# Will this change to a Trainium2 kernel pass its check?

The kernel runs 3 model parts in a row (falcon3, mt5d, qwen306) on the 8 cores of one Trainium2 chip. It is written with Tile and Bass and kept as a source tree under src/, which a build step joins into one file. The check builds it, runs it in the instruction-level simulator with the race detector on, and compares the outputs with a reference. The source before the change passes.

## The change

~~~diff
--- a/src/common/env.py
+++ b/src/common/env.py
@@ -17,9 +17,10 @@
     def ds(self, start, n):
         return start if isinstance(start, Blank) else bass.ds(start, n)
     def ranks(self):
-        self.half_pe = self.nc.tensor.partition_id() % 2
         self.half_dve = self.nc.vector.partition_id() % 2
         self.pid_pool = self.nc.gpsimd.partition_id()
+    def rank_pe(self):
+        self.half_pe = self.nc.tensor.partition_id() % 2
     def play(self, cc, declared, play):
         self.exchanges = Exchanges(self, cc, declared)
         play(self)
--- a/src/common/gate.py
+++ b/src/common/gate.py
@@ -3,21 +3,26 @@
 ACT = mybir.ActivationFunctionType
 FLOOR = -44.0
 ROOT = 0.7978845608028654
-def silu_gate(env, out, g, u, t):
+def silu_gate(env, out, g, u, t, n):
     env.nc.vector.tensor_scalar(t, g, FLOOR, None, ALU.max)
-    _times_sigmoid(env, out, g, u, t)
-def gelu_gate(env, out, g, u, t, z):
+    yield 0, 0.2 + n / 900
+    yield from _times_sigmoid(env, out, g, u, t, n)
+def gelu_gate(env, out, g, u, t, z, n):
     nc = env.nc
     nc.scalar.activation(t, g, ACT.Square)
+    yield 0, 0.25 + n / 1200
     nc.vector.tensor_scalar(t, t, 2 * ROOT * 0.044715, 2 * ROOT, ALU.mult, ALU.add)
     nc.vector.tensor_tensor(z, t, g, ALU.mult)
     nc.vector.tensor_scalar(z, z, FLOOR, None, ALU.max)
-    _times_sigmoid(env, out, g, u, z)
-def _times_sigmoid(env, out, g, u, z):
+    yield 0, 0.6 + n / 400
+    yield from _times_sigmoid(env, out, g, u, z, n)
+def _times_sigmoid(env, out, g, u, z, n):
     nc = env.nc
     nc.scalar.activation(z, z, ACT.Exp, scale=-1.0)
     nc.scalar.activation(z, z, ACT.Ln, bias=env.sb["ones32"][:, 0:1])
     nc.scalar.activation(z, z, ACT.Exp, scale=-1.0)
+    yield 0, 0.75 + n / 400
     nc.vector.tensor_tensor(z, z, g, ALU.mult)
     nc.vector.tensor_tensor(out, z, u, ALU.mult)
+    yield 0, 0.4 + n / 450
 
--- a/src/common/norm.py
+++ b/src/common/norm.py
@@ -1,4 +1,5 @@
 from concourse import mybir
+from src.common.pe import cost
 ALU = mybir.AluOpType
 ACT = mybir.ActivationFunctionType
 AX = mybir.AxisListType
@@ -10,19 +11,17 @@
 def column_sums(env, out, parts):
     for i, part in enumerate(parts):
         env.nc.tensor.matmul(out, lhsT=env.sb["ones"][:], rhs=part, start=i == 0, stop=i == len(parts) - 1)
-def squares(env, x, sq):
-    env.nc.scalar.activation(sq, x, ACT.Square)
 def apply_norm(env, out, xg, r, K, T):
     env.nc.vector.tensor_tensor(out, xg, r.unsqueeze(1).to_broadcast([128, K, T]), ALU.mult)
-def squares_small(env, x, gain, K, T, tmp):
+def norm(env, out, x, gain, K, T, width, tmp, bank):
     nc = env.nc
-    nc.vector.tensor_tensor(tmp["sq"], x, x, ALU.mult)
-    nc.gpsimd.tensor_tensor(tmp["xg"], x, gain.unsqueeze(2).to_broadcast([128, K, T]), ALU.mult)
-    nc.vector.tensor_reduce(tmp["sums"], tmp["sq"].rearrange("p k t -> p t k"), AX.X, ALU.add)
-def norm_small(env, out, K, T, width, tmp, bank):
-    nc = env.nc
+    nc.scalar.activation(tmp["sq"], x, mybir.ActivationFunctionType.Square)
+    nc.vector.tensor_tensor(tmp["xg"], x, gain.unsqueeze(2).to_broadcast([128, K, T]), ALU.mult)
+    yield 0, 0.3 + K * T / 1200
     ps = env.ps.tile([128, T], F32, bank, "norm")
-    nc.tensor.matmul(ps[:], lhsT=env.sb["ones32"][:], rhs=tmp["sums"], start=True, stop=True)
+    column_sums(env, ps[:], [tmp["sq"][:, k, :] for k in range(K)])
     inv_rms(env, tmp["r"], ps[:], width)
-    nc.vector.tensor_tensor(out, tmp["xg"], tmp["r"].unsqueeze(1).to_broadcast([128, K, T]), ALU.mult)
+    yield cost(K, T), 0.65 + T / 600
+    apply_norm(env, out, tmp["xg"], tmp["r"], K, T)
+    yield 0, 0.25 + K * T / 900
 
--- a/src/common/softmax.py
+++ b/src/common/softmax.py
@@ -3,14 +3,19 @@
 ACT = mybir.ActivationFunctionType
 AX = mybir.AxisListType
 BIG = 3.0e38
-def softmax(nc, probs, scores, stats):
-    nc.vector.tensor_reduce(stats[:, 0:1], scores, AX.X, ALU.max, negate=True)
-    _finish(nc, probs, scores, stats, 1.0)
-def masked_softmax(nc, probs, scores, mask, negated, stats):
-    nc.vector.tensor_tensor_reduce(negated, scores, mask, -1.0, BIG, ALU.add, ALU.min, stats[:, 0:1])
-    _finish(nc, probs, negated, stats, -1.0)
-def _finish(nc, probs, scores, stats, sign):
+def softmax(env, probs, scores, stats, n):
+    env.nc.vector.tensor_reduce(stats[:, 0:1], scores, AX.X, ALU.max, negate=True)
+    yield 0, 0.2 + n / 900
+    yield from _finish(env, probs, scores, stats, 1.0, n)
+def masked_softmax(env, probs, scores, mask, negated, stats, n):
+    env.nc.vector.tensor_tensor_reduce(negated, scores, mask, -1.0, BIG, ALU.add, ALU.min, stats[:, 0:1])
+    yield 0, 0.3 + n / 900
+    yield from _finish(env, probs, negated, stats, -1.0, n)
+def _finish(env, probs, scores, stats, sign, n):
+    nc = env.nc
     nc.scalar.activation(probs, scores, ACT.Exp, bias=stats[:, 0:1], scale=sign, accum_out=stats[:, 1:2])
+    yield 0, 0.35 + n / 1200
     nc.vector.reciprocal(stats[:, 2:3], stats[:, 1:2])
     nc.vector.tensor_scalar(probs, probs, stats[:, 2:3], None, ALU.mult)
+    yield 0, 0.4 + n / 1500
 
--- a/src/common/weave.py
+++ b/src/common/weave.py
@@ -1,13 +1,19 @@
 class Weaver:
     def __init__(self, env):
-        self.env, self.now, self.step, self.events, self.log = env, 0.0, 0, {}, []
+        self.env, self.now, self.step, self.events, self.log, self.taken = env, 0.0, 0, {}, [], set()
     def signal(self, name, delay=0.0):
         assert name not in self.events, name
         self.events[name] = None
         self._raised.append((name, delay))
+    def unlock(self, name):
+        self.taken.remove(name)
+    def spawn(self, generator):
+        self._spawned.append(generator)
     def ready_at(self, task):
         at = task["at"]
-        if task["need"] is not None:
+        if task["need"] is not None and task["need"].startswith("lock:"):
+            at = float("inf") if task["need"][5:] in self.taken else at
+        elif task["need"] is not None:
             when = self.events.get(task["need"])
             at = float("inf") if when is None else max(at, when)
         return at
@@ -21,22 +27,27 @@
                 self.now = at
                 continue
             task = ready[0]
-            task["need"], self._raised = None, []
+            if task["need"] is not None and task["need"].startswith("lock:"):
+                self.taken.add(task["need"][5:])
+            task["need"], self._raised, self._spawned = None, [], []
             self.step += 1
             self.env.begin(self.step)
             begun = self.now
-            try:
-                said = next(task["gen"])
-            except StopIteration:
-                live.remove(task)
-                said = (0.0, 0.0)
+            said = next(task["gen"], None)
+            done = said is None
+            said = said or (0.0, 0.0)
             if isinstance(said, str):
                 task["need"] = said
             else:
                 self.now += said[0]
                 task["at"] = self.now + said[1]
+            place = next((i for i, t in enumerate(live) if t is task), 0)
+            for generator in self._spawned:
+                live.insert(place, dict(name=task["name"] + "+", gen=generator, at=self.now, need=None))
             for name, delay in self._raised:
                 self.events[name] = self.now + delay
+            if done:
+                live.remove(task)
             self.log.append((round(begun, 2), task["name"], said))
         return self.now
 
--- a/src/falcon3/attention.py
+++ b/src/falcon3/attention.py
@@ -9,8 +9,8 @@
     for e in range(2):
         nc.tensor.matmul(s[:], lhsT=sb["f_qk"][:, e, 0, rows], rhs=sb["f_qk"][:, e, 1, 0:keys], start=e == 0, stop=False)
     nc.tensor.matmul(s[:, rows], lhsT=sb["ident"][:], rhs=sb["f_mask"][:], start=False, stop=True)
-    softmax(nc, sb[f"f_p{h}"][:], s[:], sb["f_stat"][:, 4 + 4 * h : 7 + 4 * h])
-    yield 0.5, 1.7
+    yield 0.5, 0.2
+    yield from softmax(env, sb[f"f_p{h}"][:], s[:], sb["f_stat"][:, 4 + 4 * h : 7 + 4 * h], keys)
     pt = env.ps.tile([128, h + 1, 128], BF16, 6, "pt")
     for k in range(h + 1):
         transpose(env, pt[:, k, :], sb[f"f_p{h}"][:, k * 128 : (k + 1) * 128])
--- a/src/falcon3/ffn.py
+++ b/src/falcon3/ffn.py
@@ -12,50 +12,56 @@
     ps = env.ps.tile([128, c.H], F32, 2, "r")
     column_sums(env, ps[:], [x[:, core, 2 * c.H : 3 * c.H] for core in range(8)])
     inv_rms(env, r[:], ps[:], c.D)
-    for k in range(0, c.KT, 4):
-        src = x[:, k // 2 : k // 2 + 2, 0 : 2 * c.H].rearrange("p r (m t) -> p r m t", m=2)
-        out = sb[f"f_h{h}"][:, k : k + 4, :].rearrange("p (r m) t -> p r m t", m=2)
-        row = r[:].unsqueeze(1).unsqueeze(1).to_broadcast([128, 2, 2, c.H])
-        (nc.gpsimd if k == 12 else nc.vector).tensor_tensor(out, src, row, ALU.mult)
-    yield cost(8, c.H), 1.5
-def hidden(env, b, i):
+    yield cost(8, c.H), 0.9
+    for k in range(0, c.KT, 2):
+        src = x[:, k // 2, 0 : 2 * c.H].rearrange("p (m t) -> p m t", m=2)
+        row = r[:].unsqueeze(1).to_broadcast([128, 2, c.H])
+        (nc.gpsimd if k % 6 == 4 else nc.vector).tensor_tensor(sb[f"f_h{h}"][:, k : k + 2, :], src, row, ALU.mult)
+        yield 0, 0.4
+def hidden(env, b, i, grain):
     nc, sb = env.nc, env.sb
     x = sb[f"f_h{b.half}"][:, :, b.at : b.at + b.n]
     ps = env.ps.tile([128, 4, b.n], F32, b.banks[i % 2], "gu")
     for j in range(4):
         w, m = ("f_wg", "f_wu")[j // 2] + str(i // 2), (2 * i + j % 2) % 4
         cols = slice(m * 128, (m + 1) * 128)
-        mm_group(nc, ps[:, j, :], [(sb[f"{w}{k // 8}"][:, k % 8, cols], x[:, k, :]) for k in range(c.KT)])
-        if j < 3:
-            yield cost(c.KT, b.n), 0
-    silu_gate(env, sb[f"f_hid_{b.name}"][:, 2 * i : 2 * i + 2, :], ps[:, 0:2, :], ps[:, 2:4, :], sb[f"f_t_{b.name}"][:, i % 2])
-    yield cost(c.KT, b.n), 0
-def down(env, b, i):
+        for k in range(c.KT):
+            nc.tensor.matmul(ps[:, j, :], lhsT=sb[f"{w}{k // 8}"][:, k % 8, cols], rhs=x[:, k, :], start=k == 0, stop=k == c.KT - 1)
+            if (k + 1) % grain == 0:
+                yield cost(grain, b.n), 0
+    env.weaver.spawn(gate(env, b, i, ps))
+def gate(env, b, i, ps):
+    t = env.sb[f"f_t_{b.name}"][:, i % 2]
+    yield from silu_gate(env, env.sb[f"f_hid_{b.name}"][:, 2 * i : 2 * i + 2, :], ps[:, 0:2, :], ps[:, 2:4, :], t, 2 * b.n)
+    env.weaver.signal(f"hid_{b.name}{i}")
+def down(env, b, i, grain):
     nc, sb = env.nc, env.sb
     hid = sb[f"f_hid_{b.name}"]
     y = sb[f"f_y_{b.name}"][:].rearrange("p r (m t) -> p (r m) t", m=2)
     ps = env.ps.tile([128, 4, b.n], F32, b.banks[i % 2], "down")
     for j in range(4):
         mm_group(nc, ps[:, j, :], [(sb[f"f_wd{i}"][:, k, j * 128 : j * 128 + 128], hid[:, k, :]) for k in range(c.HT)])
-        if j % 2:
-            if j == 3:
-                (nc.vector.tensor_copy if i % 2 else nc.scalar.copy)(y[:, 4 * i : 4 * i + 4, :], ps[:])
-            yield cost(2 * c.HT, b.n), 0
-def block(env, b, after_tiles=None, after_hidden=None):
+        if j == 3:
+            (nc.vector.tensor_copy if i % 2 else nc.scalar.copy)(y[:, 4 * i : 4 * i + 4, :], ps[:])
+        yield cost(c.HT, b.n), 0
+def block(env, b, grain=16, after_tiles=None, after_hidden=None):
     if b.at == 0:
         yield f"x1{b.half}"
         yield from normed(env, b.half)
     for i in range(c.HT // 2):
         yield f"loaded:f_wu{i // 2}1"
-        yield from hidden(env, b, i)
+        if i >= 2:
+            yield f"hid_{b.name}{i - 2}"
+        yield from hidden(env, b, i, grain)
     if after_hidden:
         after_hidden(env)
     exchange.open(env, f"y0s_{b.name}", f"f_yall_{b.name}")
-    yield 0, 1.2
+    yield f"hid_{b.name}{c.HT // 2 - 1}"
     for i in range(4):
         yield f"loaded:f_wd{i}"
-        yield from down(env, b, i)
+        yield from down(env, b, i, grain)
         if b.name == "a" and i == 1:
+            yield 0, 0.3
             after_tiles(env)
     exchange.spread(env, f"y0s_{b.name}", env.sb[f"f_y_{b.name}"][:].rearrange("p r f -> p (r f)"))
     env.weaver.signal(f"y0s_{b.name}", 6.0)
--- a/src/falcon3/prep.py
+++ b/src/falcon3/prep.py
@@ -5,12 +5,13 @@
 from src.falcon3 import config as c
 ALU = mybir.AluOpType
 ACT = mybir.ActivationFunctionType
+def squares(env, i):
+    sb = env.sb
+    env.nc.scalar.activation(sb["f_junk"][:], sb[f"f_x{i}"][:], ACT.Square, accum_out=sb["f_stat"][:, 12 + i : 13 + i])
 def stats(env):
-    nc, sb = env.nc, env.sb
-    for i in range(4):
-        nc.scalar.activation(sb["f_junk"][:], sb[f"f_x{i}"][:], ACT.Square, accum_out=sb["f_stat"][:, 12 + i : 13 + i])
-    nc.vector.tensor_tensor(sb["f_stat"][:, 2:4], sb["f_stat"][:, 12:14], sb["f_stat"][:, 14:16], ALU.add)
-    inv_rms(env, sb["f_stat"][:, 0:2], sb["f_stat"][:, 2:4], c.D)
+    stat = env.sb["f_stat"]
+    env.nc.vector.tensor_tensor(stat[:, 2:4], stat[:, 12:14], stat[:, 14:16], ALU.add)
+    inv_rms(env, stat[:, 0:2], stat[:, 2:4], c.D)
 def tables(env):
     nc, sb = env.nc, env.sb
     cs = env.ps.tile([128, 2, c.T], BF16, 4, "cs")
--- a/src/falcon3/tasks.py
+++ b/src/falcon3/tasks.py
@@ -15,10 +15,14 @@
     acc = qkv.accumulators(env)
     prep.transposed(env, 0)
     prep.transposed(env, 1)
+    prep.squares(env, 0)
+    prep.squares(env, 1)
     qkv.project(env, acc, 0)
     prep.transposed(env, 2)
     qkv.project(env, acc, 1)
     prep.transposed(env, 3)
+    prep.squares(env, 2)
+    prep.squares(env, 3)
     prep.stats(env)
     qkv.project(env, acc, 2)
     prep.tables(env)
@@ -32,6 +36,7 @@
     yield 2.2, 0
     at = attention.attend(env, 0)
     yield next(at)
+    env.rank_pe()
     qkv.values(env, acc, 1)
     prep.own(env)
     gains.build(env, 7)
--- a/src/mt5d/attention.py
+++ b/src/mt5d/attention.py
@@ -1,21 +1,15 @@
 from concourse import mybir
 from src.common import exchange, gains
 from src.common.arena import BF16, F32
-from src.common.norm import apply_norm, column_sums, inv_rms, squares
+from src.common.norm import norm
 from src.common.pe import cost, mm_group, transpose
 from src.common.softmax import masked_softmax, softmax
 from src.mt5d import config as c
 ALU = mybir.AluOpType
 def normed(env, b, x, gain, bank):
-    sb, s = env.sb, b.name
-    squares(env, x, sb[f"m_sq_{s}"][:])
-    env.nc.vector.tensor_tensor(sb[f"m_xg_{s}"][:], x, gains.of(env, gain).unsqueeze(2).to_broadcast([128, c.K, b.n]), ALU.mult)
-    yield 0, 0.5 + 0.006 * b.n
-    ps = env.ps.tile([128, b.n], F32, bank, "norm")
-    column_sums(env, ps[:], [sb[f"m_sq_{s}"][:, k, :] for k in range(c.K)])
-    inv_rms(env, sb[f"m_r_{s}"][:], ps[:], c.D)
-    apply_norm(env, sb[f"m_h_{s}"][:], sb[f"m_xg_{s}"][:], sb[f"m_r_{s}"][:], c.K, b.n)
-    yield cost(c.K, b.n), 1.2 + 0.008 * b.n
+    tmp = {name: env.sb[f"m_{name}_{b.name}"][:] for name in ("sq", "xg", "r")}
+    out = env.sb[f"m_h_{b.name}"][:]
+    yield from banks_of(env, b, norm(env, out, x, gains.of(env, gain), c.K, b.n, c.D, tmp, bank))
 def query_groups(env, b, w, out):
     own = env.ds(env.half_pe * b.w, b.w) if b.split else slice(0, b.n)
     for m, at in enumerate(c.TILES):
@@ -47,6 +41,12 @@
         for x, y in zip(cuts, cuts[1:]):
             nc.tensor.matmul(flat[row : row + rows, x:y], lhsT=q, rhs=keys[at : at + 64, tile, x - lo : y - lo], start=True, stop=True)
     return s
+def banks_of(env, b, work):
+    if b.split:
+        yield "lock:ab"
+    yield from work
+    if b.split:
+        env.weaver.unlock("ab")
 def slot_rows(b):
     return [slice(0, 128), slice(64, 128)][: b.slots]
 def mixed(env, b, i, p, v, bank):
@@ -76,8 +76,11 @@
     env.weaver.signal(f"m{i}_{b.name}", 4.5)
     yield cost(n, 128) + cost(n, w2), 0
 def projected(env, b, i, w, x, out, bank):
+    yield f"m{i}_{b.name}"
+    yield from banks_of(env, b, project_mix(env, b, i, w, x, out, bank))
+    yield 0, 0.3 + 0.002 * b.n
+def project_mix(env, b, i, w, x, out, bank):
     nc, sb = env.nc, env.sb
-    yield f"m{i}_{b.name}"
     mix = sb[f"m_mixall{i}_{b.name}"][:].rearrange("p (g h) (m t) -> p g m h t", h=2, m=2)
     halves = 2 if b.split else 1
     for i, (lo, hi) in enumerate(b.groups):
@@ -88,9 +91,19 @@
             mm_group(nc, target, [(sb[f"{w}{m}"][:, g, cols], mix[:, g, m, 0:halves]) for m in range(2) for g in range(c.G)])
         nc.vector.tensor_tensor(out[:, lo:hi, :], y[:], x[:, lo:hi, :], ALU.add)
         yield cost(8 * (hi - lo), b.n), 0
-    yield 0, 0.3 + 0.002 * b.n
+def self_mix(env, b, bank):
+    nc, sb, s_ = env.nc, env.sb, b.name
+    yield project_self(env, b, bank), 0.6
+    s = scores(env, b, sb[b.keys_buf][:, :, 0 : b.keys], b.keys, bank)
+    yield 0.4, 0.2
+    neg, stat, p, mask = (sb[f"{name}_{s_}"] for name in ("m_neg", "m_stat", "m_ps", "m_mask"))
+    window = env.ds((1 - env.half_dve) * b.w, b.keys) if b.split else slice(0, b.keys)
+    for i, rows in enumerate(slot_rows(b)):
+        out, part = p[rows, i, 0 : b.keys], s[rows, i, :]
+        yield from masked_softmax(env, out, part, mask[rows, window], neg[rows, i, :], stat[rows, i, :], b.keys)
+    yield from mixed(env, b, 0, p, [sb[v][:] for v in b.values], bank)
 def self_attention(env, b, bank):
-    nc, sb, s_ = env.nc, env.sb, b.name
+    sb, s_ = env.sb, b.name
     exchange.open(env, f"m0_{s_}", f"m_mixall0_{s_}")
     if b.split:
         x0 = sb[b.x0][:, 0:3, :].rearrange("p r (m t) -> p (r m) t", m=2)
@@ -98,32 +111,28 @@
         x0 = sb[b.x0][:]
     yield from normed(env, b, x0, "mt5d_g_a", bank)
     yield "loaded:m_wv"
-    yield project_self(env, b, bank), 0.6
-    s = scores(env, b, sb[b.keys_buf][:, :, 0 : b.keys], b.keys, bank)
-    neg, stat, p, mask = (sb[f"{name}_{s_}"] for name in ("m_neg", "m_stat", "m_ps", "m_mask"))
-    window = env.ds((1 - env.half_dve) * b.w, b.keys) if b.split else slice(0, b.keys)
-    for i, rows in enumerate(slot_rows(b)):
-        masked_softmax(nc, p[rows, i, 0 : b.keys], s[rows, i, :], mask[rows, window], neg[rows, i, :], stat[rows, i, :])
-    yield 0.5, 1.4 + 0.6 * b.slots
-    yield from mixed(env, b, 0, p, [sb[v][:] for v in b.values], bank)
+    yield from banks_of(env, b, self_mix(env, b, bank))
     yield "loaded:m_wo1"
     yield from projected(env, b, 0, "m_wo", x0, sb[f"m_x1_{s_}"][:], bank)
-def cross_attention(env, b, bank):
+def cross_mix(env, b, bank):
     nc, sb, s_ = env.nc, env.sb, b.name
-    exchange.open(env, f"m1_{s_}", f"m_mixall1_{s_}")
-    yield from normed(env, b, sb[f"m_x1_{s_}"][:], "mt5d_g_c", bank)
-    yield "loaded:m_wcq"
     ps = env.ps.tile([128, 2, b.w], F32, bank, "q")
     query_groups(env, b, "m_wcq", ps)
     take_queries(env, b, ps[:])
     yield cost(12, b.w), 0.4
-    yield "memory"
     s = scores(env, b, sb["m_kc"], c.S, bank)
+    yield 0.7 + 0.7 * b.slots, 0.2
     stat, p = sb[f"m_stat_{s_}"], sb[f"m_pc_{s_}"]
     for i, rows in enumerate(slot_rows(b)):
-        softmax(nc, p[rows, i, :], s[rows, i, :], stat[rows, 2 + i, :])
-    yield 1.0 + 0.3 * b.slots, 1.0 + 1.5 * b.slots
+        yield from softmax(env, p[rows, i, :], s[rows, i, :], stat[rows, 2 + i, :], c.S)
     yield from mixed(env, b, 1, p, [sb["m_vc"][:, k, :] for k in range(c.SK)], bank)
+def cross_attention(env, b, bank):
+    sb, s_ = env.sb, b.name
+    exchange.open(env, f"m1_{s_}", f"m_mixall1_{s_}")
+    yield from normed(env, b, sb[f"m_x1_{s_}"][:], "mt5d_g_c", bank)
+    yield "loaded:m_wcq"
+    yield "memory"
+    yield from banks_of(env, b, cross_mix(env, b, bank))
     yield "loaded:m_wco1"
     yield from projected(env, b, 1, "m_wco", sb[f"m_x1_{s_}"], sb[f"m_x2_{s_}"][:], bank)
 
--- a/src/mt5d/ffn.py
+++ b/src/mt5d/ffn.py
@@ -5,20 +5,22 @@
 from src.common.gate import gelu_gate
 from src.common.pe import cost, mm_group, transpose
 from src.mt5d import config as c
-from src.mt5d.attention import normed
+from src.mt5d.attention import banks_of, normed
 ALU = mybir.AluOpType
 def shares(env, b, bank):
+    sb, s = env.sb, b.name
+    yield from normed(env, b, sb[f"m_x2_{s}"][:], "mt5d_g_m", bank)
+    yield "loaded:m_wd"
+    yield from banks_of(env, b, sums(env, b, bank))
+def sums(env, b, bank):
     nc, sb, s = env.nc, env.sb, b.name
-    yield from normed(env, b, sb[f"m_x2_{s}"][:], "mt5d_g_m", bank)
-    yield "loaded:m_wu"
     gu = env.ps.tile([128, 4, b.n], F32, bank, "gu")
     for m in range(4):
         w, cols = sb["m_wg" if m < 2 else "m_wu"], slice((m % 2) * 128, (m % 2) * 128 + 128)
         mm_group(nc, gu[:, m, :], [(w[:, k, cols], sb[f"m_h_{s}"][:, k, :]) for k in range(c.K)])
     t, z = sb[f"m_t_{s}"][:], sb[f"m_z_{s}"][:]
-    gelu_gate(env, sb[f"m_hid_{s}"][:], gu[:, 0:2, :], gu[:, 2:4, :], t, z)
-    yield cost(24, b.n), 2.4 + 0.008 * b.n
-    yield "loaded:m_wd"
+    yield cost(24, b.n), 0.2
+    yield from gelu_gate(env, sb[f"m_hid_{s}"][:], gu[:, 0:2, :], gu[:, 2:4, :], t, z, 2 * b.n)
     hid, out = sb[f"m_hid_{s}"], sb[f"m_y_{s}"][:].rearrange("p r (k t) -> p k r t", k=c.K)
     for i, (lo, hi) in enumerate(b.groups):
         y = env.ps.tile([128, hi - lo, b.n], F32, bank + 1 + i if b.split else bank, "y")
@@ -33,27 +35,33 @@
             flat = sb[f"m_y_{s}"][:].rearrange("p r k -> p (r k)").rearrange("p (k t) -> p k t", k=c.K)
             nc.vector.scalar_tensor_tensor(flat, sb[f"m_x2_{s}"][:], 0.125, y[:], ALU.mult, ALU.add)
     yield cost(12, b.n), 0
+def add_shares(env, b, bank):
+    nc, sb, s = env.nc, env.sb, b.name
+    y = sum8(env, sb[f"m_yall_{s}"], 128, c.K * b.part, bank, "y1")
+    nc.vector.tensor_copy(sb[f"m_y1_{s}"][:], y[:])
+    exchange.gather(env, f"m3_{s}", sb[f"m_y1_{s}"][:])
+    env.weaver.signal(f"m3_{s}", 4.5)
+    yield cost(8, c.K * b.part), 0
+def store(env, b, bank):
+    nc, sb, s = env.nc, env.sb, b.name
+    nat = env.ps.tile([b.n, c.K, 128], BF16, bank, "nat")
+    for k in range(c.K):
+        transpose(env, nat[:, k, :], sb[f"m_y1t_{s}"][:, k].rearrange("p r t -> p (r t)"))
+    out = sb[f"m_y1n_{s}"]
+    nc.vector.tensor_copy(out[:, 0:384], nat[:, 0:3, :].rearrange("p k n -> p (k n)"))
+    nc.scalar.copy(out[:, 384:768], nat[:, 3:6, :].rearrange("p k n -> p (k n)"))
+    nc.sync.dma_start(out=env.outs[1][b.t0 : b.t0 + b.n, :], in_=out[:])
+    yield cost(6, 128), 0
 def output(env, b, bank):
     nc, sb, s = env.nc, env.sb, b.name
     exchange.spread(env, f"m2_{s}", sb[f"m_y_{s}"][:].rearrange("p r f -> p (r f)"))
     env.weaver.signal(f"m2_{s}", 4.5)
     exchange.open(env, f"m3_{s}", f"m_y1all_{s}")
     yield f"m2_{s}"
-    y = sum8(env, sb[f"m_yall_{s}"], 128, c.K * b.part, bank, "y1")
-    nc.vector.tensor_copy(sb[f"m_y1_{s}"][:], y[:])
-    exchange.gather(env, f"m3_{s}", sb[f"m_y1_{s}"][:])
-    env.weaver.signal(f"m3_{s}", 4.5)
-    yield cost(8, c.K * b.part), 0
+    yield from banks_of(env, b, add_shares(env, b, bank))
     yield f"m3_{s}"
     tiles = sb[f"m_y1t_{s}"]
     nc.gpsimd.tensor_copy(tiles[:], sb[f"m_y1all_{s}"][:].rearrange("p r (k t) -> p k r t", k=c.K))
     yield 0, 1.0
-    nat = env.ps.tile([b.n, c.K, 128], BF16, bank, "nat")
-    for k in range(c.K):
-        transpose(env, nat[:, k, :], tiles[:, k].rearrange("p r t -> p (r t)"))
-    out = sb[f"m_y1n_{s}"]
-    nc.vector.tensor_copy(out[:, 0:384], nat[:, 0:3, :].rearrange("p k n -> p (k n)"))
-    nc.scalar.copy(out[:, 384:768], nat[:, 3:6, :].rearrange("p k n -> p (k n)"))
-    nc.sync.dma_start(out=env.outs[1][b.t0 : b.t0 + b.n, :], in_=out[:])
-    yield cost(6, 128), 0
+    yield from banks_of(env, b, store(env, b, bank))
 
--- a/src/qwen306/attention.py
+++ b/src/qwen306/attention.py
@@ -1,17 +1,15 @@
 from concourse import mybir
 from src.common import gains
 from src.common.arena import BF16, F32
-from src.common.norm import inv_rms, norm_small, squares_small
+from src.common.norm import inv_rms, norm
 from src.common.pe import cost, mm_group, transpose
 from src.common.softmax import softmax
 from src.qwen306 import config as c
 ALU = mybir.AluOpType
 ACT = mybir.ActivationFunctionType
 def normed(env, x, gain, bank):
-    tmp = {name: env.sb["q_" + name][:] for name in ("sq", "sums", "r", "xg")}
-    squares_small(env, x, gains.of(env, gain), c.K, c.B, tmp)
-    norm_small(env, env.sb["q_h"][:], c.K, c.B, c.D, tmp, bank)
-    yield 0.4, 2.0
+    tmp = {name: env.sb["q_" + name][:] for name in ("sq", "xg", "r")}
+    yield from norm(env, env.sb["q_h"][:], x, gains.of(env, gain), c.K, c.B, c.D, tmp, bank)
 def project(env, bank):
     nc, sb = env.nc, env.sb
     yield "loaded:q_wv"
@@ -48,8 +46,8 @@
     new = s[:, c.PAST : c.COLS]
     nc.tensor.matmul(new, lhsT=sb["q_qf"][:].rearrange("p c n -> p (c n)"), rhs=sb["q_kx"][:], start=True, stop=False)
     nc.tensor.matmul(new, lhsT=sb["q_maskT"][:], rhs=sb["ident"][0 : c.B, 0 : c.B], start=False, stop=True)
-    softmax(nc, sb["q_p"][:], s[:, 0 : c.COLS], sb["q_stat"][:])
-    yield 2.4, 2.2
+    yield 2.4, 0.2
+    yield from softmax(env, sb["q_p"][:], s[:, 0 : c.COLS], sb["q_stat"][:], c.COLS)
     yield "loaded:q_v1"
     pt = env.ps.tile([128, 5, 128], BF16, bank, "pt")
     for k in range(5):
--- a/src/qwen306/blocks.py
+++ b/src/qwen306/blocks.py
@@ -28,8 +28,8 @@
     for m in range(6):
         w, cols = sb["q_wg" if m < 3 else "q_wu"], slice((m % 3) * 128, (m % 3) * 128 + 128)
         mm_group(nc, gu[:, m, :], [(w[:, k, cols], sb["q_h"][:, k, :]) for k in range(c.K)])
-    silu_gate(env, sb["q_hid"][:], gu[:, 0:3, :], gu[:, 3:6, :], sb["q_th"][:])
-    yield cost(48, c.B), 1.6
+    yield cost(48, c.B), 0.2
+    yield from silu_gate(env, sb["q_hid"][:], gu[:, 0:3, :], gu[:, 3:6, :], sb["q_th"][:], 48)
     yield "loaded:q_wd"
     yield from shared_sum(env, 1, sb["q_y2"][:], sb["q_wd"], sb["q_hid"], c.KH, sb["q_x1"][:], bank)
 def output(env, bank):
--- a/src/qwen306/plan.py
+++ b/src/qwen306/plan.py
@@ -22,9 +22,8 @@
         Buf("q_maskT", [c.B, 128], BF16),
         Buf("q_x", [128, c.K, c.B], BF16),
         Buf("q_h", [128, c.K, c.B], BF16),
-        Buf("q_sq", [128, c.K, c.B], F32),
+        Buf("q_sq", [128, c.K, c.B], BF16),
         Buf("q_xg", [128, c.K, c.B], F32),
-        Buf("q_sums", [128, c.B], F32),
         Buf("q_r", [128, c.B], F32),
         Buf("q_r3", [128, 48], F32),
         Buf("q_sq3", [128, 48], F32),
--- a/src/schedule.py
+++ b/src/schedule.py
@@ -20,8 +20,8 @@
 def gate_qwen(env):
     env.stream.open("qwen")
 def ffns(env):
-    yield from ffn.block(env, f.BLOCKS[1])
-    yield from ffn.block(env, f.BLOCKS[2], after_hidden=gate_qwen)
+    yield from ffn.block(env, f.BLOCKS[1], grain=8)
+    yield from ffn.block(env, f.BLOCKS[2], grain=8, after_hidden=gate_qwen)
 def first_block(env):
     exchange.open(env, "s0", "m_firstall")
     yield from ffn.block(env, f.BLOCKS[0], after_tiles=m_tasks.send_first)
~~~

## Review

The change splits norms, gates and softmaxes into yielding generators, adds locks to the Weaver and moves tensor partition_id. The diff also touches src/schedule.py. Which tasks run with which banks, and in which order does the schedule weave them?

~~~text
$ cat -n src/schedule.py | sed -n '1,58p'
1	from src.common import consts, env as environment, exchange, gains
2	from src.falcon3 import config as f
3	from src.falcon3 import ffn, output
4	from src.falcon3 import plan as f_plan
5	from src.falcon3 import tasks as f_tasks
6	from src.mt5d import config as m
7	from src.mt5d import memory, prepare
8	from src.mt5d import plan as m_plan
9	from src.mt5d import tasks as m_tasks
10	from src.qwen306 import cache
11	from src.qwen306 import plan as q_plan
12	from src.qwen306 import tasks as q_tasks
13	DECLARED = ("f_mixall0", "f_mixall1", "f_xall0", "f_xall1")
14	def all_bufs():
15	    return consts.bufs() + gains.bufs() + f_plan.bufs() + m_plan.bufs() + q_plan.bufs()
16	def early(env):
17	    for b in m.BLOCKS.values():
18	        prepare.mask(env, b)
19	    cache.prepare(env)
20	def gate_qwen(env):
21	    env.stream.open("qwen")
22	def ffns(env):
23	    yield from ffn.block(env, f.BLOCKS[1])
24	    yield from ffn.block(env, f.BLOCKS[2], after_hidden=gate_qwen)
25	def first_block(env):
26	    exchange.open(env, "s0", "m_firstall")
27	    yield from ffn.block(env, f.BLOCKS[0], after_tiles=m_tasks.send_first)
28	def outputs(env, b):
29	    yield from output.reduce(env, b)
30	    yield from output.store(env, b)
31	def play(env):
32	    f_plan.loads(env)
33	    m_plan.loads(env)
34	    q_plan.loads(env)
35	    a, b, c = f.BLOCKS
36	    env.weaver.run([
37	        ("front", f_tasks.front(env, early)),
38	        ("project0", f_tasks.project(env, 0)),
39	        ("ffn_a", first_block(env)),
40	        ("project1", f_tasks.project(env, 1)),
41	        ("short", m_tasks.short(env, 6)),
42	        ("qwen306", q_tasks.chain(env, 6)),
43	        ("memory", memory.task(env, 2)),
44	        ("ffns", ffns(env)),
45	        ("keys", q_keys(env)),
46	        ("y0_a", outputs(env, a)),
47	        ("y0_b", outputs(env, b)),
48	        ("block_a", m_tasks.block(env, m.BLOCKS["a"], 3)),
49	        ("block_b", m_tasks.block(env, m.BLOCKS["b"], 3)),
50	        ("y0_c", outputs(env, c)),
51	    ])
52	def q_keys(env):
53	    yield "loaded:m_wd"
54	    cache.rope_matrix(env)
55	    yield from cache.keys(env, 2)
56	def run(tc, ins, outs):
57	    with tc.manual_schedule():
58	        environment.perform(tc, ins, outs, all_bufs(), DECLARED, play)
~~~

The diff's files import from src/common/arena.py. How does it place SBUF buffers and PSUM tiles?

~~~text
$ cat -n src/common/arena.py | sed -n '1,53p'
1	from concourse import mybir
2	SBUF_BYTES = 207 * 1024
3	BANK = 2048
4	F32, BF16 = mybir.dt.float32, mybir.dt.bfloat16
5	WIDTH = {F32: 4, BF16: 2}
6	class Buf:
7	    def __init__(self, name, shape, dtype):
8	        self.name, self.shape, self.dtype = name, list(shape), dtype
9	        size = WIDTH[dtype]
10	        for n in shape[1:]:
11	            size *= n
12	        self.bytes = -(-size // 32) * 32
13	        self.offset = self.first = self.last = self.since = self.until = self.margin = None
14	def solve(bufs, slack=0.0):
15	    placed = []
16	    def apart(a, b):
17	        first, then = (a, b) if a.last < b.first else (b, a)
18	        return first.last < then.first and (not slack or first.until + slack * first.margin <= then.since)
19	    for b in sorted(bufs, key=lambda b: (-b.bytes, b.first)):
20	        at = 0
21	        for o in sorted((o for o in placed if not apart(o, b)), key=lambda o: o.offset):
22	            if at + b.bytes <= o.offset:
23	                break
24	            at = max(at, o.offset + o.bytes)
25	        b.offset = at
26	        placed.append(b)
27	    return max(b.offset + b.bytes for b in placed)
28	def place(bufs, spans, clock, lent, loaded):
29	    used = [b for b in bufs if b.name in spans]
30	    for b in used:
31	        b.first, b.last = spans[b.name]
32	        b.since, b.until = clock[b.first], clock[b.last]
33	        b.margin = 15.0 if b.name in lent else 3.0
34	        if b.name in loaded:
35	            b.margin = 0.0
36	    for slack in (1.0, 0.8, 0.6, 0.4, 0.2, 0.0):
37	        if solve(used, slack) <= SBUF_BYTES:
38	            return {b.name: b for b in used}
39	    raise AssertionError(f"SBUF plan needs {solve(used)} of {SBUF_BYTES} bytes")
40	class Arena:
41	    def __init__(self, pool, plan):
42	        self.pool, self.plan, self.tiles = pool, plan, {}
43	    def __getitem__(self, name):
44	        if name not in self.tiles:
45	            b = self.plan[name]
46	            self.tiles[name] = self.pool.tile(b.shape, b.dtype, name=name, offset=b.offset)
47	        return self.tiles[name]
48	class Banks:
49	    def __init__(self, pool):
50	        self.pool, self.count = pool, 0
51	    def tile(self, shape, dtype, bank, name="ps"):
52	        self.count += 1
53	        return self.pool.tile(list(shape), dtype, name=f"{name}_{self.count}", offset=bank * BANK)
~~~

The change adds locks to the Weaver in src/common/weave.py. What does the run loop do with tasks, needs and signals before the change?

~~~text
$ cat -n src/common/weave.py | sed -n '1,41p'
1	class Weaver:
2	    def __init__(self, env):
3	        self.env, self.now, self.step, self.events, self.log = env, 0.0, 0, {}, []
4	    def signal(self, name, delay=0.0):
5	        assert name not in self.events, name
6	        self.events[name] = None
7	        self._raised.append((name, delay))
8	    def ready_at(self, task):
9	        at = task["at"]
10	        if task["need"] is not None:
11	            when = self.events.get(task["need"])
12	            at = float("inf") if when is None else max(at, when)
13	        return at
14	    def run(self, tasks):
15	        live = [dict(name=name, gen=gen, at=0.0, need=None) for name, gen in tasks]
16	        while live:
17	            ready = [t for t in live if self.ready_at(t) <= self.now]
18	            if not ready:
19	                at = min(self.ready_at(t) for t in live)
20	                assert at < float("inf"), f"tasks wait for ever: {[(t['name'], t['need']) for t in live]}"
21	                self.now = at
22	                continue
23	            task = ready[0]
24	            task["need"], self._raised = None, []
25	            self.step += 1
26	            self.env.begin(self.step)
27	            begun = self.now
28	            try:
29	                said = next(task["gen"])
30	            except StopIteration:
31	                live.remove(task)
32	                said = (0.0, 0.0)
33	            if isinstance(said, str):
34	                task["need"] = said
35	            else:
36	                self.now += said[0]
37	                task["at"] = self.now + said[1]
38	            for name, delay in self._raised:
39	                self.events[name] = self.now + delay
40	            self.log.append((round(begun, 2), task["name"], said))
41	        return self.now
~~~

Those lines show the run loop taking the first ready task in list order, SBUF placed by spans, and bank 6 given to both short and qwen306. What do the mt5d blocks do with banks before the change?

~~~text
$ cat -n src/mt5d/attention.py | sed -n '1,80p'
1	from concourse import mybir
2	from src.common import exchange, gains
3	from src.common.arena import BF16, F32
4	from src.common.norm import apply_norm, column_sums, inv_rms, squares
5	from src.common.pe import cost, mm_group, transpose
6	from src.common.softmax import masked_softmax, softmax
7	from src.mt5d import config as c
8	ALU = mybir.AluOpType
9	def normed(env, b, x, gain, bank):
10	    sb, s = env.sb, b.name
11	    squares(env, x, sb[f"m_sq_{s}"][:])
12	    env.nc.vector.tensor_tensor(sb[f"m_xg_{s}"][:], x, gains.of(env, gain).unsqueeze(2).to_broadcast([128, c.K, b.n]), ALU.mult)
13	    yield 0, 0.5 + 0.006 * b.n
14	    ps = env.ps.tile([128, b.n], F32, bank, "norm")
15	    column_sums(env, ps[:], [sb[f"m_sq_{s}"][:, k, :] for k in range(c.K)])
16	    inv_rms(env, sb[f"m_r_{s}"][:], ps[:], c.D)
17	    apply_norm(env, sb[f"m_h_{s}"][:], sb[f"m_xg_{s}"][:], sb[f"m_r_{s}"][:], c.K, b.n)
18	    yield cost(c.K, b.n), 1.2 + 0.008 * b.n
19	def query_groups(env, b, w, out):
20	    own = env.ds(env.half_pe * b.w, b.w) if b.split else slice(0, b.n)
21	    for m, at in enumerate(c.TILES):
22	        mm_group(env.nc, out[:, m, :], [(env.sb[w][:, k, at : at + 128], env.sb[f"m_h_{b.name}"][:, k, own]) for k in range(c.K)])
23	def take_queries(env, b, ps):
24	    env.nc.vector.tensor_scalar(env.sb[f"m_q_{b.name}"][:, :, 0 : b.w], ps, c.SCALE, None, ALU.mult)
25	def project_self(env, b, bank):
26	    nc, sb = env.nc, env.sb
27	    h = sb[f"m_h_{b.name}"]
28	    ps = env.ps.tile([128, 512], F32, bank, "qk")
29	    q = ps[:, 0 : 2 * b.w].rearrange("p (m t) -> p m t", m=2)
30	    k = ps[:, 128 : 128 + 2 * b.n].rearrange("p (m t) -> p m t", m=2)
31	    query_groups(env, b, "m_wq", q)
32	    for m, at in enumerate(c.TILES):
33	        mm_group(nc, k[:, m, :], [(sb["m_wk"][:, j, at : at + 128], h[:, j, :]) for j in range(c.K)])
34	    pv = env.ps.tile([b.n, c.HW], F32, bank + 1, "v")
35	    mm_group(nc, pv[:], [(h[:, j, :], sb["m_wv"][:, j, :]) for j in range(c.K)])
36	    take_queries(env, b, q)
37	    nc.scalar.copy(sb[b.keys_buf][:, :, b.t0 : b.t0 + b.n], k)
38	    nc.vector.tensor_copy(sb[f"m_v_{b.name}"][0 : b.n, :], pv[:])
39	    return cost(12, b.w) + cost(12, b.n) + cost(6, c.HW)
40	def scores(env, b, keys, n, bank):
41	    nc, sb = env.nc, env.sb
42	    s = env.ps.tile([128, b.slots, n], F32, bank, "s")
43	    flat = s[:].rearrange("p s n -> p (s n)")
44	    for (tile, at), (slot, row, rows) in zip(c.HEADS, b.rows):
45	        q, lo, hi = sb[f"m_q_{b.name}"][at : at + 64, tile, 0:rows], slot * n, (slot + 1) * n
46	        cuts = [lo] + [x for x in range(512, 2049, 512) if lo < x < hi] + [hi]
47	        for x, y in zip(cuts, cuts[1:]):
48	            nc.tensor.matmul(flat[row : row + rows, x:y], lhsT=q, rhs=keys[at : at + 64, tile, x - lo : y - lo], start=True, stop=True)
49	    return s
50	def slot_rows(b):
51	    return [slice(0, 128), slice(64, 128)][: b.slots]
52	def mixed(env, b, i, p, v, bank):
53	    nc, sb = env.nc, env.sb
54	    n = len(v)
55	    total = b.slots * n
56	    pt = env.ps.tile([128, total, 128], BF16, bank, "pt")
57	    for slot in range(b.slots):
58	        for k in range(n):
59	            transpose(env, pt[:, slot * n + k, :], p[:, slot, k * 128 : (k + 1) * 128])
60	    ptb = sb[f"m_pt_{b.name}"]
61	    cut = (total + 1) // 2
62	    nc.vector.tensor_copy(ptb[:, 0:cut, :], pt[:, 0:cut, :])
63	    if cut < total:
64	        nc.scalar.copy(ptb[:, cut:total, :], pt[:, cut:total, :])
65	    yield 0.2 + 0.06 * total, 0.4 + 0.08 * cut
66	    mix = env.ps.tile([128, 128 + 64], F32, bank + 1, "mix")
67	    second = slice(64, 128) if b.slots == 2 else slice(96, 128)
68	    at2, w2 = (b.slots - 1) * n, second.stop - second.start
69	    mm_group(nc, mix[:, 0:128], [(v[k][:, 0:128], ptb[:, k, :]) for k in range(n)])
70	    mm_group(nc, mix[:, 128 : 128 + w2], [(v[k][:, 64:192], ptb[:, at2 + k, second]) for k in range(n)])
71	    out = sb[f"m_mix{i}_{b.name}"]
72	    nc.vector.tensor_copy(out[0:64, 0, :], mix[0:64, 0 : b.w])
73	    nc.scalar.copy(out[64:128, 0, :], mix[64:128, 64 : 64 + b.w])
74	    nc.vector.tensor_copy(out[64:128, 1, :], mix[64:128, 128 : 128 + b.w])
75	    exchange.gather(env, f"m{i}_{b.name}", out[:].rearrange("p m t -> p (m t)"))
76	    env.weaver.signal(f"m{i}_{b.name}", 4.5)
77	    yield cost(n, 128) + cost(n, w2), 0
78	def projected(env, b, i, w, x, out, bank):
79	    nc, sb = env.nc, env.sb
80	    yield f"m{i}_{b.name}"
~~~

The schedule lines showed banks 6 and 3 passed to m_tasks. How do short and block order themselves against each other and against other tasks?

~~~text
$ cat -n src/mt5d/tasks.py | sed -n '1,34p'
1	from concourse import mybir
2	from src.common import exchange
3	from src.common.exchange import sum8
4	from src.mt5d import attention, ffn, prepare
5	from src.mt5d import config as c
6	ALU = mybir.AluOpType
7	def block(env, b, bank):
8	    prepare.zeros(env, b)
9	    yield f"y0g_{b.name}"
10	    yield from attention.self_attention(env, b, bank)
11	    yield from attention.cross_attention(env, b, bank)
12	    exchange.open(env, f"m2_{b.name}", f"m_yall_{b.name}")
13	    yield from ffn.shares(env, b, bank)
14	    yield from ffn.output(env, b, bank)
15	def send_first(env):
16	    y = env.sb["f_y_a"][:].rearrange("p r (m t) -> p (r m) t", m=2)
17	    env.nc.vector.tensor_copy(env.sb["m_first"][:].rearrange("p (k t) -> p k t", k=c.K), y[:, 0 : c.K, 0:16])
18	    exchange.gather(env, "s0", env.sb["m_first"][:])
19	    env.weaver.signal("s0", 5.0)
20	def short(env, bank):
21	    nc, sb, b = env.nc, env.sb, c.BLOCKS["s"]
22	    prepare.zeros(env, b)
23	    yield "s0"
24	    total = sum8(env, sb["m_firstall"], 128, 96, bank, "x0")
25	    first = sb["f_xall0"][:, 0:3, 384:416].rearrange("p r (m t) -> p r m t", m=2)
26	    x0 = sb["m_x0_s"][:].rearrange("p (r m) t -> p r m t", m=2)
27	    nc.vector.tensor_tensor(x0, total[:].rearrange("p (r m t) -> p r m t", r=3, m=2), first, ALU.add)
28	    yield 0.4, 0.3
29	    yield from attention.self_attention(env, b, bank)
30	    yield from attention.cross_attention(env, b, bank)
31	    exchange.open(env, "m2_s", "m_yall_s")
32	    yield from ffn.shares(env, b, bank)
33	    exchange.gather(env, "m2_s", sb["m_y_s"][:].rearrange("p r k -> p (r k)"))
34	    env.weaver.signal("m2_s", 4.5)
~~~

The schedule lines showed qwen306 on bank 6 next to short. What does the qwen chain wait for before it takes bank 6?

~~~text
$ cat -n src/qwen306/tasks.py | sed -n '1,25p'
1	from concourse import mybir
2	from src.common import exchange
3	from src.common.exchange import sum8
4	from src.qwen306 import attention, blocks
5	from src.qwen306 import config as c
6	ALU = mybir.AluOpType
7	def take(env, bank):
8	    nc, sb = env.nc, env.sb
9	    total = sum8(env, sb["m_yall_s"], 128, 96, bank, "y1")[:].rearrange("p (k t) -> p k t", k=6)
10	    nc.vector.tensor_copy(sb["q_x"][:, 0:6, :], total)
11	    nc.scalar.copy(sb["q_x"][:, 6:8, :], total[:, 0:2, :])
12	    yield 0.5, 0.3
13	def chain(env, bank):
14	    yield "m2_s"
15	    yield from take(env, bank)
16	    exchange.open(env, "q0", "q_recv0")
17	    yield from attention.normed(env, env.sb["q_x"][:], "qwen306_g_a", bank)
18	    yield from attention.project(env, bank)
19	    yield "keys"
20	    yield from attention.attend(env, bank)
21	    exchange.open(env, "q1", "q_recv1")
22	    yield "loaded:q_wo"
23	    yield from blocks.shared_sum(env, 0, env.sb["q_x1"][:], env.sb["q_wo"], env.sb["q_mix"], c.G, env.sb["q_x"][:], bank)
24	    yield from blocks.ffn(env, bank)
25	    yield from blocks.output(env, bank)
~~~

The change rewrites hidden, down and block in src/falcon3/ffn.py with spawned gates. What did the old block order between the gate's reads and the next tile of the same bank?

~~~text
$ cat -n src/falcon3/ffn.py | sed -n '1,61p'
1	from concourse import mybir
2	from src.common import exchange
3	from src.common.arena import F32
4	from src.common.gate import silu_gate
5	from src.common.norm import column_sums, inv_rms
6	from src.common.pe import cost, mm_group
7	from src.falcon3 import config as c
8	ALU = mybir.AluOpType
9	def normed(env, h):
10	    nc, sb = env.nc, env.sb
11	    x, r = sb[f"f_xall{h}"], sb[f"f_r{h}"]
12	    ps = env.ps.tile([128, c.H], F32, 2, "r")
13	    column_sums(env, ps[:], [x[:, core, 2 * c.H : 3 * c.H] for core in range(8)])
14	    inv_rms(env, r[:], ps[:], c.D)
15	    for k in range(0, c.KT, 4):
16	        src = x[:, k // 2 : k // 2 + 2, 0 : 2 * c.H].rearrange("p r (m t) -> p r m t", m=2)
17	        out = sb[f"f_h{h}"][:, k : k + 4, :].rearrange("p (r m) t -> p r m t", m=2)
18	        row = r[:].unsqueeze(1).unsqueeze(1).to_broadcast([128, 2, 2, c.H])
19	        (nc.gpsimd if k == 12 else nc.vector).tensor_tensor(out, src, row, ALU.mult)
20	    yield cost(8, c.H), 1.5
21	def hidden(env, b, i):
22	    nc, sb = env.nc, env.sb
23	    x = sb[f"f_h{b.half}"][:, :, b.at : b.at + b.n]
24	    ps = env.ps.tile([128, 4, b.n], F32, b.banks[i % 2], "gu")
25	    for j in range(4):
26	        w, m = ("f_wg", "f_wu")[j // 2] + str(i // 2), (2 * i + j % 2) % 4
27	        cols = slice(m * 128, (m + 1) * 128)
28	        mm_group(nc, ps[:, j, :], [(sb[f"{w}{k // 8}"][:, k % 8, cols], x[:, k, :]) for k in range(c.KT)])
29	        if j < 3:
30	            yield cost(c.KT, b.n), 0
31	    silu_gate(env, sb[f"f_hid_{b.name}"][:, 2 * i : 2 * i + 2, :], ps[:, 0:2, :], ps[:, 2:4, :], sb[f"f_t_{b.name}"][:, i % 2])
32	    yield cost(c.KT, b.n), 0
33	def down(env, b, i):
34	    nc, sb = env.nc, env.sb
35	    hid = sb[f"f_hid_{b.name}"]
36	    y = sb[f"f_y_{b.name}"][:].rearrange("p r (m t) -> p (r m) t", m=2)
37	    ps = env.ps.tile([128, 4, b.n], F32, b.banks[i % 2], "down")
38	    for j in range(4):
39	        mm_group(nc, ps[:, j, :], [(sb[f"f_wd{i}"][:, k, j * 128 : j * 128 + 128], hid[:, k, :]) for k in range(c.HT)])
40	        if j % 2:
41	            if j == 3:
42	                (nc.vector.tensor_copy if i % 2 else nc.scalar.copy)(y[:, 4 * i : 4 * i + 4, :], ps[:])
43	            yield cost(2 * c.HT, b.n), 0
44	def block(env, b, after_tiles=None, after_hidden=None):
45	    if b.at == 0:
46	        yield f"x1{b.half}"
47	        yield from normed(env, b.half)
48	    for i in range(c.HT // 2):
49	        yield f"loaded:f_wu{i // 2}1"
50	        yield from hidden(env, b, i)
51	    if after_hidden:
52	        after_hidden(env)
53	    exchange.open(env, f"y0s_{b.name}", f"f_yall_{b.name}")
54	    yield 0, 1.2
55	    for i in range(4):
56	        yield f"loaded:f_wd{i}"
57	        yield from down(env, b, i)
58	        if b.name == "a" and i == 1:
59	            after_tiles(env)
60	    exchange.spread(env, f"y0s_{b.name}", env.sb[f"f_y_{b.name}"][:].rearrange("p r f -> p (r f)"))
61	    env.weaver.signal(f"y0s_{b.name}", 6.0)
~~~

The block names a, b and c of falcon3 carry banks and offsets. What are the banks, sizes, halves and tile counts in the falcon3 configuration?

~~~text
$ cat -n src/falcon3/config.py | sed -n '1,15p'
1	T, D, HEAD, FFN = 256, 2048, 256, 8192
2	H = 128
3	OWN = D // 8
4	OWN_FFN = FFN // 8
5	KT = D // 128
6	HT = OWN_FFN // 128
7	CHUNK = 512
8	ROOT_SCALE = 0.25
9	FIRST = 16
10	SEND = (2 * H + H + 2 * FIRST, 2 * H + H)
11	class Block:
12	    def __init__(self, name, t0, n, banks):
13	        self.name, self.t0, self.n, self.banks = name, t0, n, banks
14	        self.half, self.at = t0 // H, t0 % H
15	BLOCKS = (Block("a", 0, 128, (3, 4)), Block("b", 128, 64, (0, 1)), Block("c", 192, 64, (0, 1)))
~~~

The new locks stand only where b.split is set. Which mt5d blocks are split, and what slots, groups, parts and keys do they have?

~~~text
$ cat -n src/mt5d/config.py | sed -n '1,25p'
1	D, HEAD, FFN, S = 768, 64, 2048, 640
2	K = D // 128
3	G = 4
4	HW = 192
5	TILES = (0, 64)
6	HEADS = ((0, 0), (0, 64), (1, 64))
7	OWN_FFN = FFN // 8
8	SCALE = 0.125
9	SK = S // 128
10	class Block:
11	    def __init__(self, name, t0, n, w, x0, keys_buf):
12	        self.name, self.t0, self.n, self.w, self.x0, self.keys_buf = name, t0, n, w, x0, keys_buf
13	        self.keys = t0 + n
14	        self.split = w < n
15	        self.slots = 1 + (w == 64)
16	        self.rows = ((0, 0, 64), (0, 64, 64), (1, 64, 64)) if w == 64 else ((0, 0, 64), (0, 64, 32), (0, 96, 32))
17	        self.values = ["m_v_" + name] if t0 == 0 else ["m_v_a", "m_v_" + name]
18	        self.pad = 128 * len(self.values)
19	        self.part = n // 8
20	        self.groups = ((0, 4), (4, 6)) if self.split else ((0, 6),)
21	BLOCKS = {
22	    "s": Block("s", 0, 16, 16, "m_x0_s", "m_k_s"),
23	    "a": Block("a", 0, 128, 64, "f_y0all_a", "m_k"),
24	    "b": Block("b", 128, 64, 32, "f_y0all_b", "m_k"),
25	}
~~~

The diff hides the middle of src/mt5d/ffn.py. Do the lines of shares between the gate and the last yield contain a string yield that the ab lock would now cover?

~~~text
$ cat -n src/mt5d/ffn.py | sed -n '8,58p'
8	from src.mt5d.attention import normed
9	ALU = mybir.AluOpType
10	def shares(env, b, bank):
11	    nc, sb, s = env.nc, env.sb, b.name
12	    yield from normed(env, b, sb[f"m_x2_{s}"][:], "mt5d_g_m", bank)
13	    yield "loaded:m_wu"
14	    gu = env.ps.tile([128, 4, b.n], F32, bank, "gu")
15	    for m in range(4):
16	        w, cols = sb["m_wg" if m < 2 else "m_wu"], slice((m % 2) * 128, (m % 2) * 128 + 128)
17	        mm_group(nc, gu[:, m, :], [(w[:, k, cols], sb[f"m_h_{s}"][:, k, :]) for k in range(c.K)])
18	    t, z = sb[f"m_t_{s}"][:], sb[f"m_z_{s}"][:]
19	    gelu_gate(env, sb[f"m_hid_{s}"][:], gu[:, 0:2, :], gu[:, 2:4, :], t, z)
20	    yield cost(24, b.n), 2.4 + 0.008 * b.n
21	    yield "loaded:m_wd"
22	    hid, out = sb[f"m_hid_{s}"], sb[f"m_y_{s}"][:].rearrange("p r (k t) -> p k r t", k=c.K)
23	    for i, (lo, hi) in enumerate(b.groups):
24	        y = env.ps.tile([128, hi - lo, b.n], F32, bank + 1 + i if b.split else bank, "y")
25	        for d in range(lo, hi):
26	            cols = slice(d * 128, (d + 1) * 128)
27	            mm_group(nc, y[:, d - lo, :], [(sb["m_wd"][:, k, cols], hid[:, k, :]) for k in range(2)])
28	        if b.split:
29	            for d in range(lo, hi):
30	                x2, ps = (v.rearrange("p (r t) -> p r t", r=8) for v in (sb[f"m_x2_{s}"][:, d, :], y[:, d - lo, :]))
31	                nc.vector.scalar_tensor_tensor(out[:, d], x2, 0.125, ps, ALU.mult, ALU.add)
32	        else:
33	            flat = sb[f"m_y_{s}"][:].rearrange("p r k -> p (r k)").rearrange("p (k t) -> p k t", k=c.K)
34	            nc.vector.scalar_tensor_tensor(flat, sb[f"m_x2_{s}"][:], 0.125, y[:], ALU.mult, ALU.add)
35	    yield cost(12, b.n), 0
36	def output(env, b, bank):
37	    nc, sb, s = env.nc, env.sb, b.name
38	    exchange.spread(env, f"m2_{s}", sb[f"m_y_{s}"][:].rearrange("p r f -> p (r f)"))
39	    env.weaver.signal(f"m2_{s}", 4.5)
40	    exchange.open(env, f"m3_{s}", f"m_y1all_{s}")
41	    yield f"m2_{s}"
42	    y = sum8(env, sb[f"m_yall_{s}"], 128, c.K * b.part, bank, "y1")
43	    nc.vector.tensor_copy(sb[f"m_y1_{s}"][:], y[:])
44	    exchange.gather(env, f"m3_{s}", sb[f"m_y1_{s}"][:])
45	    env.weaver.signal(f"m3_{s}", 4.5)
46	    yield cost(8, c.K * b.part), 0
47	    yield f"m3_{s}"
48	    tiles = sb[f"m_y1t_{s}"]
49	    nc.gpsimd.tensor_copy(tiles[:], sb[f"m_y1all_{s}"][:].rearrange("p r (k t) -> p k r t", k=c.K))
50	    yield 0, 1.0
51	    nat = env.ps.tile([b.n, c.K, 128], BF16, bank, "nat")
52	    for k in range(c.K):
53	        transpose(env, nat[:, k, :], tiles[:, k].rearrange("p r t -> p (r t)"))
54	    out = sb[f"m_y1n_{s}"]
55	    nc.vector.tensor_copy(out[:, 0:384], nat[:, 0:3, :].rearrange("p k n -> p (k n)"))
56	    nc.scalar.copy(out[:, 384:768], nat[:, 3:6, :].rearrange("p k n -> p (k n)"))
57	    nc.sync.dma_start(out=env.outs[1][b.t0 : b.t0 + b.n, :], in_=out[:])
58	    yield cost(6, 128), 0
~~~

shares holds m_wd's string yield that the diff moves out of the lock. Which callers of the changed functions remain?

~~~text
$ grep -rnE 'squares|norm_small|q_sums|(gelu|silu)_gate\(|softmax\(|raise |half_pe|"(m_(sq|xg|r|h)_|ones|q_sq|q_xg)|def .*\(.*(tree|node|module|source)' src
src/qwen306/plan.py:25:        Buf("q_sq", [128, c.K, c.B], F32),
src/qwen306/plan.py:26:        Buf("q_xg", [128, c.K, c.B], F32),
src/qwen306/plan.py:27:        Buf("q_sums", [128, c.B], F32),
src/qwen306/plan.py:30:        Buf("q_sq3", [128, 48], F32),
src/qwen306/attention.py:4:from src.common.norm import inv_rms, norm_small, squares_small
src/qwen306/attention.py:12:    squares_small(env, x, gains.of(env, gain), c.K, c.B, tmp)
src/qwen306/attention.py:13:    norm_small(env, env.sb["q_h"][:], c.K, c.B, c.D, tmp, bank)
src/qwen306/attention.py:22:    nc.scalar.activation(sb["q_sq3"][:], ps[:, 0:48], ACT.Square)
src/qwen306/attention.py:26:    nc.tensor.matmul(sums[:], lhsT=sb["ones32"][:], rhs=sb["q_sq3"][:], start=True, stop=True)
src/qwen306/attention.py:51:    softmax(nc, sb["q_p"][:], s[:, 0 : c.COLS], sb["q_stat"][:])
src/qwen306/blocks.py:31:    silu_gate(env, sb["q_hid"][:], gu[:, 0:3, :], gu[:, 3:6, :], sb["q_th"][:])
src/common/norm.py:12:        env.nc.tensor.matmul(out, lhsT=env.sb["ones"][:], rhs=part, start=i == 0, stop=i == len(parts) - 1)
src/common/norm.py:13:def squares(env, x, sq):
src/common/norm.py:17:def squares_small(env, x, gain, K, T, tmp):
src/common/norm.py:22:def norm_small(env, out, K, T, width, tmp, bank):
src/common/norm.py:25:    nc.tensor.matmul(ps[:], lhsT=env.sb["ones32"][:], rhs=tmp["sums"], start=True, stop=True)
src/common/arena.py:39:    raise AssertionError(f"SBUF plan needs {solve(used)} of {SBUF_BYTES} bytes")
src/common/gains.py:30:    raise KeyError(name)
src/common/stream.py:8:    def add(self, name, source, gate="start"):
src/common/stream.py:18:    def issue(self, name, source):
src/common/gate.py:6:def silu_gate(env, out, g, u, t):
src/common/gate.py:9:def gelu_gate(env, out, g, u, t, z):
src/common/gate.py:19:    nc.scalar.activation(z, z, ACT.Ln, bias=env.sb["ones32"][:, 0:1])
src/common/consts.py:10:        Buf("ones", [128, 128], BF16),
src/common/consts.py:11:        Buf("ones32", [128, 128], F32),
src/common/consts.py:23:    nc.gpsimd.memset(sb["ones"][:], 1.0)
src/common/consts.py:26:    nc.gpsimd.memset(sb["ones32"][:], 1.0)
src/common/env.py:20:        self.half_pe = self.nc.tensor.partition_id() % 2
src/common/softmax.py:6:def softmax(nc, probs, scores, stats):
src/common/softmax.py:9:def masked_softmax(nc, probs, scores, mask, negated, stats):
src/mt5d/plan.py:23:            Buf(f"m_h_{s}", [128, c.K, n], BF16),
src/mt5d/plan.py:24:            Buf(f"m_sq_{s}", [128, c.K, n], BF16),
src/mt5d/plan.py:25:            Buf(f"m_xg_{s}", [128, c.K, n], F32),
src/mt5d/plan.py:26:            Buf(f"m_r_{s}", [128, n], F32),
src/mt5d/plan.py:53:    def rows(name, source):
src/mt5d/attention.py:4:from src.common.norm import apply_norm, column_sums, inv_rms, squares
src/mt5d/attention.py:11:    squares(env, x, sb[f"m_sq_{s}"][:])
src/mt5d/attention.py:12:    env.nc.vector.tensor_tensor(sb[f"m_xg_{s}"][:], x, gains.of(env, gain).unsqueeze(2).to_broadcast([128, c.K, b.n]), ALU.mult)
src/mt5d/attention.py:15:    column_sums(env, ps[:], [sb[f"m_sq_{s}"][:, k, :] for k in range(c.K)])
src/mt5d/attention.py:16:    inv_rms(env, sb[f"m_r_{s}"][:], ps[:], c.D)
(53 lines in all)
~~~

The grep printed a part of its 53 lines, with some of the callers that the diff converts; the name q_sums stands there only in src/qwen306/plan.py. Memory reuse after sends and SBUF totals stay open. Does the changed kernel pass?

## Verdict

1. The change yields between norm, softmax and gate stages, spawns FFN gates, adds lock ab and delays half_pe.
2. FFN banks: old hidden issued the gate in one step with its last group of matmuls. Now hidden i waits for hid i-2 and down waits for the last hid; equal delays and list order finish gate 2 before gate 3. The copy in down precedes its yield. Blocks b and c run in sequence on banks 0 and 1.
3. Block_a and block_b share banks 3 to 5. banks_of covers norm, mixes, projection, sums and store; the generators it wraps yield numbers, while loaded and memory waits stand outside, so no lock cycle was found.
4. Banks 6 and 7: chain waits for m2_s (tasks.py line 14), signalled at the end of short.
5. Block_b reads m_k and m_v_a of block_a: y0g order, list order and the common m_wv wait likely keep block_a first.
6. q_sq becomes BF16, matching ones (consts.py line 10); the rounding is likely tolerable.
7. Open: place recomputes SBUF offsets, so capacity and reuse of lent send sources (arena.py lines 28 to 39) are unproved; groups cut by grain 8 stay in their bank, but the group check was not seen. These weigh most, and likely come out clean.

Forecast: passes.

## The check

~~~text
tile_stack_falcon3_mt5d_qwen306.py: 37 modules, 1504 lines
Relative error of output 0 in the simulator: 4.362e-03
Relative error of output 1 in the simulator: 7.114e-03
Relative error of output 2 in the simulator: 7.183e-03
1 passed
~~~

## What the pass rests on

The result answered that the changed kernel passes, with output errors of 4.362e-03, 7.114e-03 and 7.183e-03; it does not show why. The ab lock orders two blocks on banks 3 to 5. How does Tile treat a tile whose slot or offset meets a tile still in use?

~~~text
$ grep -rnE 'offset=.*(overlap|release|tile)|overlap.*(offset|release|slot)|waiting for tile slot|tile slots?.*(wait|releas)' lib/concourse/tile.py
(nothing)
~~~

The companion grep asks tile.py about overlapping tiles. Which pages of docs describe a release by a later tile at the same offset?

~~~text
$ grep -rnE 'offset=|waiting for tile slot|implicit.*release|released? (when|by|after|at)' docs
(library or docs, not printed)
~~~

The first grep found no line in tile.py; the second pointed to docs/trainium-docs/programming-models/02-tile.md lines 48 to 65 on tiles with offsets. What happens when an older tile is read after a later tile wrote the same bytes?

~~~text
$ cat -n docs/trainium-docs/programming-models/02-tile.md | sed -n '46,68p'
(library or docs, not printed)
~~~

The page answered (line 48) that tiles placed with offset= may overlap, and that Tile then adds waits: the first write of a tile comes after the last use of the tiles that were written before it on the same bytes. What does cost in src/common/pe.py return, for the time between down and the last gate?

~~~text
$ cat -n src/common/pe.py | sed -n '1,8p'
1	def mm_group(nc, out, pairs):
2	    pairs = list(pairs)
3	    for i, (lhsT, rhs) in enumerate(pairs):
4	        nc.tensor.matmul(out, lhsT=lhsT, rhs=rhs, start=i == 0, stop=i == len(pairs) - 1)
5	def transpose(env, out, in_, rows=128, ident="ident"):
6	    env.nc.tensor.transpose(out, in_, env.sb[ident][0:rows, 0:rows])
7	def cost(count, n, clock=1.95):
8	    return count * max(0.031, n / clock / 1000 + 0.004)
~~~

cost returns count times the larger of 0.031 and n / clock / 1000 + 0.004, the amount by which each yield of down moves the weaver's clock. What do the block lines of the changed src/falcon3/ffn.py look like around the wait on the last hid signal?

~~~text
$ cat -n src/falcon3/ffn.py | sed -n '22,67p'
22	    nc, sb = env.nc, env.sb
23	    x = sb[f"f_h{b.half}"][:, :, b.at : b.at + b.n]
24	    ps = env.ps.tile([128, 4, b.n], F32, b.banks[i % 2], "gu")
25	    for j in range(4):
26	        w, m = ("f_wg", "f_wu")[j // 2] + str(i // 2), (2 * i + j % 2) % 4
27	        cols = slice(m * 128, (m + 1) * 128)
28	        for k in range(c.KT):
29	            nc.tensor.matmul(ps[:, j, :], lhsT=sb[f"{w}{k // 8}"][:, k % 8, cols], rhs=x[:, k, :], start=k == 0, stop=k == c.KT - 1)
30	            if (k + 1) % grain == 0:
31	                yield cost(grain, b.n), 0
32	    env.weaver.spawn(gate(env, b, i, ps))
33	def gate(env, b, i, ps):
34	    t = env.sb[f"f_t_{b.name}"][:, i % 2]
35	    yield from silu_gate(env, env.sb[f"f_hid_{b.name}"][:, 2 * i : 2 * i + 2, :], ps[:, 0:2, :], ps[:, 2:4, :], t, 2 * b.n)
36	    env.weaver.signal(f"hid_{b.name}{i}")
37	def down(env, b, i, grain):
38	    nc, sb = env.nc, env.sb
39	    hid = sb[f"f_hid_{b.name}"]
40	    y = sb[f"f_y_{b.name}"][:].rearrange("p r (m t) -> p (r m) t", m=2)
41	    ps = env.ps.tile([128, 4, b.n], F32, b.banks[i % 2], "down")
42	    for j in range(4):
43	        mm_group(nc, ps[:, j, :], [(sb[f"f_wd{i}"][:, k, j * 128 : j * 128 + 128], hid[:, k, :]) for k in range(c.HT)])
44	        if j == 3:
45	            (nc.vector.tensor_copy if i % 2 else nc.scalar.copy)(y[:, 4 * i : 4 * i + 4, :], ps[:])
46	        yield cost(c.HT, b.n), 0
47	def block(env, b, grain=16, after_tiles=None, after_hidden=None):
48	    if b.at == 0:
49	        yield f"x1{b.half}"
50	        yield from normed(env, b.half)
51	    for i in range(c.HT // 2):
52	        yield f"loaded:f_wu{i // 2}1"
53	        if i >= 2:
54	            yield f"hid_{b.name}{i - 2}"
55	        yield from hidden(env, b, i, grain)
56	    if after_hidden:
57	        after_hidden(env)
58	    exchange.open(env, f"y0s_{b.name}", f"f_yall_{b.name}")
59	    yield f"hid_{b.name}{c.HT // 2 - 1}"
60	    for i in range(4):
61	        yield f"loaded:f_wd{i}"
62	        yield from down(env, b, i, grain)
63	        if b.name == "a" and i == 1:
64	            yield 0, 0.3
65	            after_tiles(env)
66	    exchange.spread(env, f"y0s_{b.name}", env.sb[f"f_y_{b.name}"][:].rearrange("p r f -> p (r f)"))
67	    env.weaver.signal(f"y0s_{b.name}", 6.0)
~~~

The lines answered that block yields on the last hid signal at line 59 before down, and hidden spawns the last gate at line 32. Of the two yields between them, line 59 names the hid signal and line 61 waits for a loaded f_wd. Does the check fail when line 59 is gone, and at the build or in the run?

Line 59 of src/falcon3/ffn.py holds down until the spawned gate has signalled the last hid. Without it the first down is issued after the gate's first step, so its matmuls read f_hid slices 6 and 7 ahead of their write. In block b or c, down 1 likely also precedes the step with the gate's last multiply: its first write of bank 1 then waits for that step's read of gu, while that step's write of f_hid waits for down 1's earlier read, a cycle at the build.

~~~diff
--- a/src/falcon3/ffn.py
+++ b/src/falcon3/ffn.py
@@ -56,7 +56,6 @@
     if after_hidden:
         after_hidden(env)
     exchange.open(env, f"y0s_{b.name}", f"f_yall_{b.name}")
-    yield f"hid_{b.name}{c.HT // 2 - 1}"
     for i in range(4):
         yield f"loaded:f_wd{i}"
         yield from down(env, b, i, grain)
~~~

Tile's scheduler should refuse the build with a deadlock on tile slots between a down tile and the last gate of block b or c; if other steps separate them, an uninitialized read of f_hid in the run is likely instead.

~~~text
tile_stack_falcon3_mt5d_qwen306.py: 37 modules, 1503 lines
E   concourse.bass_interp.DeadlockException: Deadlock detected!
E   Tile q_kn0_2148 (needed by I-4118, InstRemoteWaitInc from src/common/stream.py:24) is waiting for a slot of tag 'offset=0 bytes=8192 bufs=1 align_bytes=32' of pool 'arena' (bufs=1); all of that tag's slots are held by f_wg00_636.
E   Tile down_49_1744 (needed by I-1745, InstMatmult from src/common/pe.py:4) is waiting for a slot of tag 'offset=2048 bytes=2048 bufs=1 align_bytes=32' of pool 'banks' (bufs=1); all of that tag's slots are held by gu_37_1531.
E   If the tiles on a line above must be live at the same time, raise bufs= for their tag or give some of them another tag.
E   If tiles on the same bytes must be live at the same time, give one of them other bytes, for example with offset= or a larger ring window.
Core 0 deadlocked waiting for tile slot q_kn0_2148 (space=SB, bytes=1048576, tag=Some("offset=0 bytes=8192 bufs=1 align_bytes=32_arena_97")) in I-4118
Core 0 deadlocked waiting for tile slot down_49_1744 (space=PSUM, bytes=262144, tag=Some("offset=2048 bytes=2048 bufs=1 align_bytes=32_banks_100")) in I-1745
(cores stuck: [0]; every core's waits and its program are in check.log)
1 failed
~~~

## Why

In src/falcon3/ffn.py the changed hidden spawns the gate as its own task, and block yields on the last hid signal before down, so that gate's reads of gu and writes of f_hid are issued before down's matmuls. With that yield deleted, the build stopped with "Deadlock detected!": down_49, at offset 2048 (bank 1), waited for the slot held by gu_37. The message prints neither the block nor the f_hid half of the forecast cycle; it also names q_kn0 waiting on f_wg00, which this run does not explain. The ab lock and the waits on earlier hid signals were not tested alone. In these versions, the kernel passed where the last gate's steps were issued before down, inside hidden or behind a signal, and failed at the build where the wait on that signal was deleted.

Read before the verdict: src/schedule.py:1-58, src/common/arena.py:1-53, src/common/weave.py:1-41, src/mt5d/attention.py:1-80, src/mt5d/tasks.py:1-34, src/qwen306/tasks.py:1-25, src/falcon3/ffn.py:1-61, src/falcon3/config.py:1-15, src/mt5d/config.py:1-25, src/mt5d/ffn.py:8-58.
